# Will this change to a Trainium2 kernel pass its check?

The kernel runs 3 model parts in a row (persimmon, moonl, qwen317) on the 8 cores of one Trainium2 chip. It is written with Tile and Bass and kept as a source tree under src/, which a build step joins into one file. The check builds it, runs it in the instruction-level simulator with the race detector on, and compares the outputs with a reference. The source before the change passes.

## The change

~~~diff
--- a/src/common/job.py
+++ b/src/common/job.py
@@ -13,7 +13,7 @@
         self.early, self.late = tc.alloc_semaphore("section_open"), tc.alloc_semaphore("section_result")
         self.stream = Stream(self, depth=12)
         self.exchange = Exchange(self)
-        self.rank, self.rank_on_act = self.sp.partition_id(), self.act.partition_id()
+        self.rank = self.sp.partition_id()
         self.done, self.results, self.sends = None, [], 0
     @contextmanager
     def section(self):
--- a/src/persimmon/norm_in.py
+++ b/src/persimmon/norm_in.py
@@ -1,47 +1,52 @@
 from concourse import mybir
 from src.common.flip import flip_rows
 from src.common.norms import layer_stats, part_stats
-from src.common.order import hold
+from src.common.order import Ring, Slot, hold
 from src.persimmon.config import BLOCKS, EPS
 Op, Act = mybir.AluOpType, mybir.ActivationFunctionType
-ROWS = 48
-ON_ACT = (2, 5, 8, 11, 14)
-def columns(job):
+ON_ACT = (2, 3, 4, 5)
+def columns(job, landed):
     m = job.mem
     job.touch(m.norm_cols16, m.norm_cols)
-    hold(job.dve, *job.norm_cols_marks)
+    hold(job.dve, landed)
     job.norm_cols_ready = job.V.tick(job.dve.tensor_copy(m.norm_cols[:], m.norm_cols16[:]))
-def norm_half(job, half, arrived):
-    m, dve = job.mem, job.dve
-    x, out = getattr(m, f"rows{half}"), getattr(m, f"normed{half}")
-    job.touch(x, out, m.room)
-    hold(dve, *arrived)
-    parts = [(i, x[:, 512 * i : 512 * i + 512]) for i in range(4)]
-    last = part_stats(job, parts, m.room[:ROWS, :])
-    mean, scale, ready = layer_stats(job, last, EPS, m.room[:ROWS, :])
-    hold(dve, ready)
-    return job.V.tick(dve.tensor_scalar(out[:], x[:], mean, scale, Op.subtract, Op.mult))
-def flip_half(job, half, normed, banks):
-    m = job.mem
-    src, out = getattr(m, f"normed{half}"), getattr(m, f"firstT{half}")
-    job.touch(src, m.norm_cols)
-    hold(job.dve, job.norm_cols_ready)
-    hold(job.act, job.norm_cols_ready)
-    block = lambda k: src[:].rearrange("p (c k) -> p k c", k=BLOCKS)[:, k, :]
-    gain, bias = (lambda k: m.norm_cols[:, 0, k : k + 1]), (lambda k: m.norm_cols[:, 1, k : k + 1])
-    marks, _ = flip_rows(job, block, ROWS, BLOCKS, banks, out, gain, bias, (normed, job.tables_ready))
-    job.result([out], marks)
-def arrange(job, half):
-    m, marks = job.mem, []
-    src = getattr(m, f"first{half}")
-    job.touch(m.hT)
-    for k in range(BLOCKS):
-        dst = m.hT[:, k, 384 * half : 384 * half + 384].rearrange("p (t r i) -> p r t i", t=3, r=8)
-        part = src[:, :, k, :].rearrange("p r (t i) -> p r t i", i=16)
-        if k in ON_ACT:
-            marks.append(job.A.tick(job.act.activation(dst, part, Act.Copy)))
+class Entry:
+    def __init__(self, job):
+        m = job.mem
+        self.job, self.rooms, self.rows = job, Ring([Slot(m.room), Slot(m.room2)]), Ring([Slot(m.normed0), Slot(m.normed1)])
+        self.tile, self.flipped = {}, {}
+    def stats(self, t):
+        job, room, x = self.job, self.rooms.next(), getattr(self.job.mem, f"input{t}")
+        job.touch(room.t, x)
+        hold(job.dve, job.x_marks[t], room.free)
+        self.tile[t] = x, room, part_stats(job, [(i, x[:, 512 * i : 512 * i + 512]) for i in range(4)], room.t[:])
+    def root(self, t):
+        x, room, last = self.tile[t]
+        self.tile[t] = x, room, layer_stats(self.job, last, EPS, room.t[:])
+    def norm(self, t):
+        job, act, dve = self.job, self.job.act, self.job.dve
+        (x, room, (mean, scale, ready)), rows = self.tile[t], self.rows.next()
+        job.touch(rows.t)
+        if t in ON_ACT:
+            shift = room.t[:, 28:29]
+            hold(dve, ready)
+            shifted = job.V.tick(dve.tensor_scalar(shift, mean, scale, -1.0, Op.mult, Op.mult))
+            hold(act, shifted, rows.free)
+            room.free = job.A.tick(act.activation(rows.t[:], x[:], Act.Identity, bias=shift, scale=scale))
         else:
-            marks.append(job.V.tick(job.dve.tensor_copy(dst, part)))
-    job.result([src], [marks[-1], marks[-2]])
-    return marks
+            hold(dve, ready, rows.free)
+            room.free = job.V.tick(dve.tensor_scalar(rows.t[:], x[:], mean, scale, Op.subtract, Op.mult))
+        self.tile[t] = rows, room.free
+    def flip(self, t, banks):
+        job, m, (rows, normed) = self.job, self.job.mem, self.tile[t]
+        job.touch(m.norm_cols, m.hT, rows.t)
+        if t == 0:
+            hold(job.dve, job.norm_cols_ready)
+            hold(job.act, job.norm_cols_ready)
+        blocks = rows.t[:].rearrange("p (c k) -> p k c", k=BLOCKS)
+        out = m.hT[:, :, 128 * t : 128 * t + 128]
+        gain, bias = (lambda k: m.norm_cols[:, 0, k : k + 1]), (lambda k: m.norm_cols[:, 1, k : k + 1])
+        marks, rows.free = flip_rows(job, lambda k: blocks[:, k, :], 128, BLOCKS, banks, out, gain, bias, (normed, job.tables_ready))
+        self.flipped[t] = [marks[0]] * (BLOCKS // 2) + [marks[1]] * (BLOCKS // 2)
+        return rows.free
 
--- a/src/persimmon/opening.py
+++ b/src/persimmon/opening.py
@@ -7,47 +7,36 @@
 class Opening:
     def __init__(self, job):
         m = self.mem = job.mem
-        self.job = job
-        job.touch(m.rows0, m.rows1)
-        batches = [Batch(job, engine, f"own_rows{half}") for half, engine in enumerate((job.sp, job.act))]
-        for j in range(3):
-            for half, batch in enumerate(batches):
-                plan.load_own_rows(job, half, j, batch)
-        self.own = [[b.landed()] for b in batches]
-        plan.load_norm_columns(job)
-        job.wqkv_marks = [[], []]
+        self.job, job.x_marks, job.wqkv_marks = job, [], [[], []]
+        plan.load_tile(job, 0)
         plan.load_projections(job, 0)
+        plan.load_tile(job, 1)
         plan.load_projections(job, 1)
+        for t in range(2, 6):
+            plan.load_tile(job, t)
         tables.load(job)
-        self.rows, self.angles = Batch(job, job.act, "rows_landed"), Batch(job, job.act, "angles_landed")
+        columns, self.rows, self.angles = (Batch(job, job.act, f"{n}_landed") for n in ("columns", "rows", "angles"))
+        plan.load_norm_columns(job, columns)
         plan.load_rows(job, self.rows, self.angles)
+        plan.load_own_rows(job)
+        plan.load_weights(job)
         job.act.preload_act_table_set("natural_log_exp_and_others")
         norms.constants(job)
+        tables.cast(job)
+        norm_in.columns(job, columns.landed())
         job.v_marks, job.qkT_marks = [None] * 6, [None] * 6
         clear(job)
-        self.rotation, self.sets, self.full, self.flipped = Rotation(job), {}, {}, {}
-    def norm(self, half):
-        job, m = self.job, self.mem
-        normed = norm_in.norm_half(job, half, self.own[half])
-        if not half:
-            tables.cast(job)
-            norm_in.columns(job)
-        norm_in.flip_half(job, half, normed, m.banks[4:6] if half else m.banks[6:8])
+        self.entry, self.rotation, self.sets, self.full = norm_in.Entry(job), Rotation(job), {}, {}
     def spread(self, vectors):
         tables.vectors(self.job, vectors)
-        spread_rows(self.job, self.rows.landed(), self.angles.landed(), self.mem.banks[6:8])
+        spread_rows(self.job, self.rows.landed(), self.angles.landed(), self.banks(2))
         turn_tables(self.job)
-    def arrange(self, half):
-        marks = norm_in.arrange(self.job, half)
-        if half:
-            plan.load_weights(self.job, marks[-2:])
-        self.flipped.update(dict.fromkeys(range(3 * half, 3 * half + 3), marks))
     def banks(self, t):
         return (self.mem.banks[t], self.mem.banks[3 + t]) if t < 3 else (self.mem.banks[1], self.mem.banks[3])
-    def all(self, t):
-        self.full[t] = project(self.job, t, self.flipped[t], *self.banks(t))
+    def part(self, t, blocks):
+        self.full[t] = project(self.job, t, self.entry.flipped[t], *self.banks(t), blocks)
     def quarter(self, t, i):
-        self.full[t] = project(self.job, t, self.flipped[t], *self.banks(t), range(4 * i, 4 * i + 4))
+        self.part(t, range(4 * i, 4 * i + 4))
     def begin(self, t):
         self.sets[t] = self.rotation.begin(t, self.full[t], *self.banks(t))
     def measure(self, t):
@@ -56,22 +45,42 @@
         self.rotation.finish(self.sets[t])
     def flip(self, t, bank):
         self.rotation.flip(t, self.sets[t], self.mem.banks[bank])
+    def enter(self, t):
+        return self.entry.flip(t, self.mem.banks[6:8])
+    def ready(self, t):
+        self.entry.root(t)
+        self.entry.norm(t)
+        if t < 5:
+            self.entry.stats(t + 1)
+    def around(self, t):
+        self.part(t, range(0, 8))
+        self.enter(t + 1)
+        self.part(t, range(8, 16))
     def projections(self, vectors):
-        self.arrange(0)
-        self.all(0)
+        self.entry.stats(0)
+        self.ready(0)
+        self.enter(0)
+        self.ready(1)
+        self.around(0)
         self.spread(vectors)
+        self.ready(2)
         self.begin(0)
-        self.all(1)
-        self.arrange(1)
+        self.around(1)
+        self.ready(3)
         self.measure(0)
         self.begin(1)
         self.finish(0)
-        self.all(2)
+        self.around(2)
+        self.ready(4)
         self.measure(1)
         self.begin(2)
         self.finish(1)
         self.flip(0, 7)
         tables.columns(self.job, self.mem.banks[6])
+        self.enter(4)
+        self.ready(5)
+    def last_tile(self):
+        plan.load_down(self.job, [self.enter(5)])
     def close(self):
         plan.load_bias_rows(self.job, [self.sets[5].summed, self.sets[5].ready])
         plan.load_base(self.job, [self.full[5]])
--- a/src/persimmon/plan.py
+++ b/src/persimmon/plan.py
@@ -10,8 +10,8 @@
 VECTORS = [f"persimmon_{n}" for n in ("g_m", "b_m", "b_up")]
 def place(mem):
     put = mem.place
-    put("first0", (128, 8, 16, 48), BF16, 0, (0, 0))
-    put("first1", (128, 8, 16, 48), BF16, 12288, (0, 0))
+    for t in range(6):
+        put(f"input{t}", (128, 2048), BF16, 4096 * t, (0, 0))
     put("gathered0", (128, 8, 16, 32), BF16, 24576, (1, 4))
     put("gathered1", (128, 8, 16, 16), BF16, 32768, (1, 4))
     put("gathered2", (128, 8, 16, 48), BF16, 36864, (1, 4))
@@ -21,7 +21,7 @@
     put("wqkv", (128, 3, 16, 256), BF16, 49152, (0, 0))
     put("wup", (128, 16, 1024), BF16, 73728, (0, 4))
     put("wdn0", (128, 2, 2048), BF16, 106496, (3, 6))
-    put("wdn1", (128, 6, 2048), BF16, 114688, (0, 6))
+    put("wdn1", (128, 6, 2048), BF16, 114688, (0.5, 6))
     put("qz", (128, 4, 768), BF16, 106496, (0, 2))
     put("wo", (128, 2, 2048), BF16, 139264, (0, 2))
     put("kT", (128, 2, 768), BF16, 147456, (1, 2))
@@ -42,8 +42,8 @@
     put("norm_cols16", (128, 2, 16), BF16, 179968, (0, 0))
     put("norm_cols", (128, 2, 16), F32, 180032, (0, 0))
     put("qkv_bias", (128, 768), BF16, 195072, (0.5, 0.5))
-    put("normed0", (48, 2048), BF16, 147456, (0, 0))
-    put("normed1", (48, 2048), BF16, 173056, (0, 0))
+    put("normed0", (128, 2048), BF16, 131072, (0, 0))
+    put("normed1", (128, 2048), BF16, 135168, (0, 0))
     put("table32", (128, 608), F32, 181248, (0, 0))
     put("vec_rows", (128, 128), BF16, 186048, (0, 0))
     put("base0", (49, 2048), BF16, 49152, (1, 2))
@@ -54,8 +54,6 @@
     attend.place(mem, "p_", 173056, (1, 2))
     for i in range(3):
         put(f"send{i}", (128, 2048), BF16, 181248 + 4096 * i, (1, 10))
-    put("firstT0", (128, 16, 48), BF16, 193536, (0, 0))
-    put("firstT1", (128, 16, 48), BF16, 195072, (0, 0))
     put("flipped0", (128, 16, 32), BF16, 193536, (1, 4))
     put("flipped1", (128, 16, 16), BF16, 194560, (1, 4))
     put("flipped2", (128, 16, 48), BF16, 195072, (1, 4))
@@ -70,11 +68,15 @@
     put("room", (128, 32), F32, 210528, (0, 11))
     put("room2", (128, 32), F32, 210656, (0, 11))
     put("eps", (128, 2), F32, 210784, (0, 11))
-def load_norm_columns(job):
+def load_tile(job, t):
+    x = getattr(job.mem, f"input{t}")
+    job.touch(x)
+    job.x_marks.append(job.stream.load(x[:], job.ins["persimmon_x"][128 * t : 128 * t + 128, :]))
+def load_norm_columns(job, batch):
     m, ins = job.mem, job.ins
     job.touch(m.norm_cols16)
-    cols = ((j, ins[f"persimmon_{n}"].rearrange("(p k) -> p k", k=16)) for j, n in enumerate(("g_a", "b_a")))
-    job.norm_cols_marks = [job.stream.load(m.norm_cols16[:, j, :], src) for j, src in cols]
+    for j, n in enumerate(("g_a", "b_a")):
+        batch.load(m.norm_cols16[:, j, :], ins[f"persimmon_{n}"].rearrange("(p k) -> p k", k=16))
 def load_projections(job, part):
     m, ks = job.mem, slice(8 * part, 8 * part + 8)
     job.touch(m.wqkv)
@@ -90,23 +92,31 @@
         at += src.shape[1]
     for j, n in enumerate(("cos", "sin")):
         angles.load(m.angles[:, j], ins[f"persimmon_{n}"].rearrange("(t p) c -> p t c", p=128))
-def load_weights(job, after):
+def load_weights(job):
     m, ins, load = job.mem, job.ins, job.stream.load
-    job.touch(m.wo, m.wup, m.wdn1)
+    job.touch(m.wo, m.wup)
     wo = ins["persimmon_w_o"].rearrange("(k p) c -> p k c", p=128)
-    job.wo_marks = [load(m.wo[:, k, :], wo[:, k, :], after) for k in range(2)]
+    job.wo_marks = [load(m.wo[:, k, :], wo[:, k, :]) for k in range(2)]
     wup = ins["persimmon_w_up"].rearrange("(k p) c -> p k c", p=128)
     job.wup_marks = [load(m.wup[:, 4 * k : 4 * k + 4, :], wup[:, 4 * k : 4 * k + 4, :]) for k in range(4)]
-    wdn = ins["persimmon_w_down"].rearrange("(k p) c -> p k c", p=128)
-    job.wdn_marks = [load(m.wdn1[:, 2 * k - 2 : 2 * k, :], wdn[:, 2 * k : 2 * k + 2, :]) for k in range(1, 4)]
+def load_down(job, after):
+    m = job.mem
+    job.touch(m.wdn1)
+    wdn = job.ins["persimmon_w_down"].rearrange("(k p) c -> p k c", p=128)
+    parts = ((m.wdn1[:, 2 * k - 2 : 2 * k, :], wdn[:, 2 * k : 2 * k + 2, :]) for k in range(1, 4))
+    job.wdn_marks = [job.stream.load(dst, src, after) for dst, src in parts]
 def load_down_rest(job, after):
     job.touch(job.mem.wdn0)
     wdn = job.ins["persimmon_w_down"].rearrange("(k p) c -> p k c", p=128)
     job.wdn_marks.append(job.stream.load(job.mem.wdn0[:], wdn[:, :2, :], after))
-def load_own_rows(job, half, j, batch):
-    rows, first = getattr(job.mem, f"rows{half}"), job.rank if batch.engine is job.sp else job.rank_on_act
-    row = first * 16 + 128 * (3 * half + j)
-    batch.load(rows[16 * j : 16 * j + 16, :], job.ins["persimmon_x"][bass.ds(row, 16), :])
+def load_own_rows(job):
+    m = job.mem
+    job.touch(m.rows0, m.rows1)
+    job.own_marks = [[], []]
+    for t in range(6):
+        rows, j = getattr(m, f"rows{t // 3}"), t % 3
+        src = job.ins["persimmon_x"][bass.ds(job.rank * 16 + 128 * t, 16), :]
+        job.own_marks[t // 3].append(job.stream.load(rows[16 * j : 16 * j + 16, :], src))
 def load_base(job, after):
     m, ins = job.mem, job.ins
     job.touch(m.base0)
--- a/src/persimmon/program.py
+++ b/src/persimmon/program.py
@@ -3,27 +3,22 @@
 from src.persimmon import attention, middle, mlp
 from src.persimmon.opening import Opening
 def opening(job, vectors):
-    m, x, waiting = job.mem, job.exchange, []
+    waiting = []
     def step():
         done = next(steps)
         if done:
             job.result([done[1]], done[2])
             waiting.append(done[:2])
-    with x.block([m.first0[:], m.first1[:]], sends=2):
-        with job.section():
-            first = Opening(job)
-            first.norm(0)
-        x.gather(m.first0[:], m.firstT0[:])
-        with job.section():
-            first.norm(1)
-        x.gather(m.first1[:], m.firstT1[:])
     with job.section():
+        first = Opening(job)
         first.projections(vectors)
         steps = attention.begin(job).tiles(range(6), job.send_rows)
         advance(steps, 2)
         for t in (3, 4, 5):
             for i in range(4):
                 first.quarter(t, i)
+                if (t, i) == (3, 0):
+                    first.last_tile()
                 step()
                 if i == 0:
                     first.flip(t - 2, 7)
@@ -40,9 +35,9 @@
         step()
         first.flip(5, 7)
         first.close()
-    return first.own, steps, waiting
-def attention_and_up(job, own, steps, waiting, begun, raised):
-    m, x = job.mem, job.exchange
+    return steps, waiting
+def attention_and_up(job, steps, waiting, begun, raised):
+    m, x, own = job.mem, job.exchange, job.own_marks
     received = m.numbered("recv", range(6))
     def sums(group, n, bank):
         return middle.sum_rows(job, group, own[0], Ring([m.banks[bank]]), range(n, n + 1), True)
~~~

## Review

The diff moves the opening's tiles in src/persimmon/plan.py: input0 to input5 replace first0 and first1, and normed0 and normed1 move to 131072 and 135168. Which tiles share those bytes, and over which phases, according to the placement lines of plan.py?

~~~text
$ cat -n src/persimmon/plan.py | sed -n '1,80p'
1	import concourse.bass as bass
2	from src.common import attend
3	from src.common.arena import BF16, F32
4	EIGHT = ("core_a", "core_b", "hbm")
5	SHARDS = {
6	    **{f"persimmon_w_{n}": (None, EIGHT) for n in ("q", "k", "v", "up")},
7	    **{f"persimmon_b_{n}": (EIGHT,) for n in ("q", "k", "v", "up")},
8	    **{f"persimmon_w_{n}": (EIGHT, None) for n in ("o", "down")},
9	}
10	VECTORS = [f"persimmon_{n}" for n in ("g_m", "b_m", "b_up")]
11	def place(mem):
12	    put = mem.place
13	    put("first0", (128, 8, 16, 48), BF16, 0, (0, 0))
14	    put("first1", (128, 8, 16, 48), BF16, 12288, (0, 0))
15	    put("gathered0", (128, 8, 16, 32), BF16, 24576, (1, 4))
16	    put("gathered1", (128, 8, 16, 16), BF16, 32768, (1, 4))
17	    put("gathered2", (128, 8, 16, 48), BF16, 36864, (1, 4))
18	    put("hT", (128, 16, 768), BF16, 24576, (0, 0))
19	    for i in range(6):
20	        put(f"recv{i}", (128, 2048), BF16, 4096 * i, (1, 11))
21	    put("wqkv", (128, 3, 16, 256), BF16, 49152, (0, 0))
22	    put("wup", (128, 16, 1024), BF16, 73728, (0, 4))
23	    put("wdn0", (128, 2, 2048), BF16, 106496, (3, 6))
24	    put("wdn1", (128, 6, 2048), BF16, 114688, (0, 6))
25	    put("qz", (128, 4, 768), BF16, 106496, (0, 2))
26	    put("wo", (128, 2, 2048), BF16, 139264, (0, 2))
27	    put("kT", (128, 2, 768), BF16, 147456, (1, 2))
28	    put("v", (128, 6, 256), BF16, 153600, (0, 2))
29	    put("hidT", (128, 8, 6, 128), BF16, 139264, (3, 6))
30	    for i in range(2):
31	        put(f"qk{i}", (128, 8, 64), F32, 156672 + 2048 * i, (0, 0))
32	        put(f"turned{i}", (128, 8, 64), F32, 160768 + 2048 * i, (0, 0))
33	        put(f"squares{i}", (128, 8, 64), F32, 164864 + 2048 * i, (0, 0))
34	        put(f"crossed{i}", (128, 8, 32), F32, 168960 + 1024 * i, (0, 0))
35	        put(f"qkr{i}", (128, 512), BF16, 171008 + 1024 * i, (0, 0))
36	        put(f"qk_sums{i}", (128, 16), F32, 180288 + 64 * i, (0, 1))
37	    put("turn_a", (128, 6, 2, 64), F32, 206432, (0.5, 0.5))
38	    put("turn_b", (128, 6, 2, 32), F32, 193536, (0.5, 0.5))
39	    put("angles", (128, 2, 6, 16), BF16, 177792, (0, 0))
40	    put("head_gain", (128, 2, 64), F32, 183744, (0, 0))
41	    put("small_rows", (1, 896), BF16, 184256, (0, 0))
42	    put("norm_cols16", (128, 2, 16), BF16, 179968, (0, 0))
43	    put("norm_cols", (128, 2, 16), F32, 180032, (0, 0))
44	    put("qkv_bias", (128, 768), BF16, 195072, (0.5, 0.5))
45	    put("normed0", (48, 2048), BF16, 147456, (0, 0))
46	    put("normed1", (48, 2048), BF16, 173056, (0, 0))
47	    put("table32", (128, 608), F32, 181248, (0, 0))
48	    put("vec_rows", (128, 128), BF16, 186048, (0, 0))
49	    put("base0", (49, 2048), BF16, 49152, (1, 2))
50	    put("res0", (48, 2048), F32, 156672, (1, 5))
51	    put("res1", (48, 2048), F32, 164864, (1, 7))
52	    for i in range(2):
53	        put(f"relu{i}", (128, 384), F32, 151552 + 1536 * i, (3, 4))
54	    attend.place(mem, "p_", 173056, (1, 2))
55	    for i in range(3):
56	        put(f"send{i}", (128, 2048), BF16, 181248 + 4096 * i, (1, 10))
57	    put("firstT0", (128, 16, 48), BF16, 193536, (0, 0))
58	    put("firstT1", (128, 16, 48), BF16, 195072, (0, 0))
59	    put("flipped0", (128, 16, 32), BF16, 193536, (1, 4))
60	    put("flipped1", (128, 16, 16), BF16, 194560, (1, 4))
61	    put("flipped2", (128, 16, 48), BF16, 195072, (1, 4))
62	    put("rows0", (48, 2048), BF16, 196608, (0, 11))
63	    put("rows1", (48, 2048), BF16, 200704, (0, 11))
64	    for t, at in enumerate((98304, 102400, 173056, 177152, 24576, 28672)):
65	        put(f"page{t}", (128, 2048), BF16, at, (9, 9) if t < 2 else (10, 10))
66	    put("table16", (128, 608), BF16, 204800, (0, 11))
67	    put("vec_cols", (128, 128), F32, 212032, (0, 11))
68	    put("bias_rows", (33, 2048), BF16, 206432, (1, 7))
69	    put("ones", (33, 128), BF16, 211776, (0, 7))
70	    put("room", (128, 32), F32, 210528, (0, 11))
71	    put("room2", (128, 32), F32, 210656, (0, 11))
72	    put("eps", (128, 2), F32, 210784, (0, 11))
73	def load_norm_columns(job):
74	    m, ins = job.mem, job.ins
75	    job.touch(m.norm_cols16)
76	    cols = ((j, ins[f"persimmon_{n}"].rearrange("(p k) -> p k", k=16)) for j, n in enumerate(("g_a", "b_a")))
77	    job.norm_cols_marks = [job.stream.load(m.norm_cols16[:, j, :], src) for j, src in cols]
78	def load_projections(job, part):
79	    m, ks = job.mem, slice(8 * part, 8 * part + 8)
80	    job.touch(m.wqkv)
~~~

plan.py:24 and the diff put wdn1 at 114688 to 139264, so it contains both new normed tiles; input0 to input5 share bytes with recv0 to recv5 at line 20. Entry.flip and enter(5) depend on flip_rows. Which engines read and write there, and what does its second return value cover?

~~~text
$ cat -n src/common/flip.py | sed -n '1,50p'
1	from concourse import mybir
2	from src.common.order import hold
3	Op, Act = mybir.AluOpType, mybir.ActivationFunctionType
4	def flip_rows(job, block, rows, blocks, banks, out, gain, bias=None, wait=(), keep=slice(None)):
5	    pe, half, marks = job.pe, (blocks + 1) // 2, []
6	    runs = lambda ap: ap.rearrange("p (j i) -> p j i", i=16)
7	    job.touch(job.mem.table16)
8	    hold(pe, *wait)
9	    for which, bank in enumerate(banks):
10	        ks = range(half) if which == 0 else range(half, blocks)
11	        job.touch(bank.pair)
12	        hold(pe, bank.free)
13	        for at, k in enumerate(ks):
14	            last = pe.transpose(bank.b16[:, rows * at : rows * at + rows], block(k), job.ident[:rows, :rows])
15	        full = job.P.tick(last)
16	        hold(job.dve if which else job.act, full)
17	        for at, k in enumerate(ks):
18	            piece, dst = runs(bank.b16[:, rows * at : rows * at + rows])[:, keep], runs(out[:, k, :])
19	            if which == 0:
20	                last = job.act.activation(dst, piece, Act.Identity, bias=bias(k) if bias else 0.0, scale=gain(k))
21	            elif bias:
22	                last = job.dve.tensor_scalar(dst, piece, gain(k), bias(k), Op.mult, Op.add)
23	            else:
24	                last = job.dve.tensor_scalar(dst, piece, gain(k), None, Op.mult)
25	        bank.free = (job.V if which else job.A).tick(last)
26	        marks.append(bank.free)
27	    return marks, full
~~~

flip.py:12-27 orders reuse of a bank by bank.free and returns as full the PE tick after the second bank's transposes. The diff interleaves Entry with Rotation and with project. Which scratch tiles, banks and waits does the rotation in src/persimmon/rotate.py use?

~~~text
$ cat -n src/persimmon/rotate.py | sed -n '1,80p'
1	from concourse import mybir
2	from src.common.norms import inverse_root
3	from src.common.order import Ring, hold
4	from src.persimmon.config import EPS, HEAD, SCALE, TILES, TURN
5	Op, Act = mybir.AluOpType, mybir.ActivationFunctionType
6	AX = mybir.AxisListType
7	PARTS = ((slice(0, TURN), slice(TURN, 2 * TURN), -1.0), (slice(TURN, 2 * TURN), slice(0, TURN), 1.0))
8	def spread_rows(job, landed, angles_landed, banks):
9	    m, pe = job.mem, job.pe
10	    job.touch(m.ones, m.small_rows, m.qkv_bias, m.head_gain, *(b.pair for b in banks))
11	    job.ones_ready = job.V.tick(job.dve.memset(m.ones[:], 1.0))
12	    hold(pe, job.ones_ready, landed)
13	    pe.matmul(banks[0].f32, m.ones[:1, :], m.small_rows[:, :512], start=True, stop=True)
14	    full = job.P.tick(pe.matmul(banks[1].f32[:, :384], m.ones[:1, :], m.small_rows[:, 512:], start=True, stop=True))
15	    hold(job.dve, full)
16	    banks[0].free = job.V.tick(job.dve.tensor_copy(m.qkv_bias[:, :512], banks[0].f32))
17	    hold(job.act, full)
18	    job.act.activation(m.qkv_bias[:, 512:], banks[1].f32[:, :256], Act.Copy)
19	    gains = m.head_gain[:].rearrange("p j e -> p (j e)")
20	    banks[1].free = job.A.tick(job.act.activation(gains, banks[1].f32[:, 256:384], Act.Copy))
21	    job.spread_marks = [banks[0].free, banks[1].free]
22	    job.angles_landed = angles_landed
23	def tables(job):
24	    m, pool, G = job.mem, job.pool, job.G
25	    job.touch(m.turn_a, m.turn_b, m.angles, m.head_gain)
26	    hold(pool, *job.spread_marks, job.angles_landed)
27	    cos, sin = m.angles[:, 0], m.angles[:, 1]
28	    for j, scale in ((0, SCALE), (1, 1.0)):
29	        every = lambda cut: m.head_gain[:, j, cut].unsqueeze(1).broadcast_to([128, TILES, cut.stop - cut.start])
30	        rest = slice(2 * TURN, HEAD)
31	        for to, other, sign in PARTS:
32	            pool.tensor_tensor(m.turn_a[:, :, j, to], cos, every(to), Op.mult)
33	            last = G.tick(pool.tensor_tensor(m.turn_b[:, :, j, to], sin, every(other), Op.mult))
34	            hold(pool, last)
35	            last = G.tick(pool.tensor_scalar(m.turn_b[:, :, j, to], m.turn_b[:, :, j, to], sign * scale, None, Op.mult))
36	        last = G.tick(pool.tensor_copy(m.turn_a[:, :, j, rest], every(rest)))
37	        if scale != 1.0:
38	            hold(pool, last)
39	            last = G.tick(pool.tensor_scalar(m.turn_a[:, :, j, :], m.turn_a[:, :, j, :], scale, None, Op.mult))
40	    job.turn_ready = last
41	def clear(job):
42	    m = job.mem
43	    job.touch(m.qz)
44	    for half in range(2):
45	        other = slice(64 - 64 * half, 128 - 64 * half)
46	        job.q_cleared = job.G.tick(job.pool.memset(m.qz[other, half::2, :], 0.0))
47	        hold(job.pool, job.q_cleared)
48	class Scratch:
49	    def __init__(self, m, i):
50	        self.qk, self.turned, self.squares = (getattr(m, f"{n}{i}") for n in ("qk", "turned", "squares"))
51	        self.crossed, self.qkr, self.sums = (getattr(m, f"{n}{i}") for n in ("crossed", "qkr", "qk_sums"))
52	        self.squared = self.reduced = self.summed = self.flipped = self.ready = None
53	class Rotation:
54	    def __init__(self, job):
55	        self.job, self.sets = job, Ring([Scratch(job.mem, i) for i in range(2)])
56	    def begin(self, t, full, qk_bank, v_bank):
57	        job, m, s = self.job, self.job.mem, self.sets.next()
58	        dve, act, pool = job.dve, job.act, job.pool
59	        job.touch(m.qkv_bias, m.v, m.turn_a, m.turn_b, qk_bank.pair, v_bank.pair)
60	        job.touch(s.qk, s.turned, s.squares, s.crossed)
61	        hold(dve, full, s.squared, s.summed, *job.spread_marks)
62	        flat = s.qk[:].rearrange("p h e -> p (h e)")
63	        qk = qk_bank.free = job.V.tick(dve.tensor_tensor(flat, qk_bank.f32, m.qkv_bias[:, :512], Op.add))
64	        hold(act, qk, s.reduced)
65	        s.squared = job.A.tick(act.activation(s.squares[:], s.qk[:], Act.Square))
66	        v_bank.free = job.V.tick(dve.tensor_tensor(m.v[:, t, :], v_bank.f32[:, :256], m.qkv_bias[:, 512:], Op.add))
67	        job.v_marks[t] = v_bank.free
68	        four = lambda ap: ap.rearrange("p (j h) e -> p j h e", j=2)
69	        spread = lambda ap: ap.unsqueeze(2).broadcast_to([128, 2, 4, ap.shape[-1]])
70	        hold(pool, qk, job.turn_ready, s.ready)
71	        turned = job.G.tick(pool.tensor_tensor(four(s.turned[:]), four(s.qk[:]), spread(m.turn_a[:, t]), Op.mult))
72	        for to, other, _ in PARTS:
73	            crossed = four(s.crossed[:, :, to])
74	            last = job.G.tick(pool.tensor_tensor(crossed, four(s.qk[:, :, other]), spread(m.turn_b[:, t, :, to]), Op.mult))
75	        hold(pool, turned, last)
76	        both = s.turned[:, :, : 2 * TURN]
77	        s.summed = job.G.tick(pool.tensor_tensor(both, both, s.crossed[:], Op.add))
78	        return s
79	    def measure(self, s):
80	        job, dve = self.job, self.job.dve
~~~

rotate.py:8-22 writes banks[2] and banks[5] under the diff's self.banks(2), frees them by DVE and Activation ticks, and lines 61-67 name no room tile. Which lines define Stream, Batch, Ring, hold and project, and where is room still used?

~~~text
$ grep -rnE 'class |def (hold|project|part_stats|layer_stats|load|landed|touch|result|place|inverse_root)\b|m(em)?\.room|rank_on_act|\.rank\b|x_marks|wdn_marks|norm_cols_marks|wo_marks' src
src/ending.py:45:    with job.tc.If(job.rank < 1):
src/ending.py:61:    with job.tc.If(job.rank < 1):
src/ending.py:75:    with job.tc.If(job.rank < 1):
src/ending.py:80:    with job.tc.If(job.rank < 1):
src/handover.py:22:            copies, _ = mlp.down(job, t, out, banks, (job.up_ready, *job.wdn_marks))
src/qwen317/project.py:6:def project(job, bank):
src/qwen317/plan.py:9:def place(mem):
src/moonl/mlp.py:6:class GateUp:
src/moonl/project.py:31:class Projection:
src/moonl/plan.py:15:def place(mem):
src/moonl/plan.py:71:    odd = job.rank % 2
src/moonl/plan.py:86:            own = src[bass.ds(job.rank * 16 + 128 * t, 16), :]
src/moonl/plan.py:91:    m, odd = job.mem, job.rank % 2
src/moonl/enter.py:9:    dve, V, room, src = job.dve, job.V, job.mem.room, src[part, :]
src/moonl/enter.py:11:    job.touch(job.mem.room, job.mem.room3)
src/moonl/enter.py:17:    out = job.mem.room3[part, 0:1]
src/moonl/enter.py:20:    room, src, out = job.mem.room3, src[part, :], normed[part, :]
src/moonl/enter.py:26:    job.touch(normed, job.mem.room3)
src/moonl/enter.py:28:    scales = job.mem.room3[part, 1:2]
src/moonl/enter.py:42:    lat, room, spin = m.latn, m.room3, m.lat32
src/moonl/attention.py:5:class View:
src/moonl/middle.py:28:        both = m.room3[:48, :]
src/moonl/program.py:3:class Steps:
src/common/arena.py:7:class Bank:
src/common/arena.py:13:class Arena:
src/common/arena.py:19:    def place(self, name, shape, dtype, at, phases):
src/common/stream.py:2:class Stream:
src/common/stream.py:6:    def load(self, dst, src, after=()):
src/common/stream.py:14:class Batch:
src/common/stream.py:17:    def load(self, dst, src):
src/common/stream.py:20:    def landed(self):
src/common/tables.py:10:def load(job):
src/common/order.py:2:class Mark(NamedTuple):
src/common/order.py:5:class Clock:
src/common/order.py:14:def hold(engine, *marks):
src/common/order.py:18:class Ring:
src/common/order.py:24:class Slot:
src/common/exchange.py:6:class Exchange:
src/common/job.py:6:class Job:
src/common/job.py:16:        self.rank, self.rank_on_act = self.sp.partition_id(), self.act.partition_id()
(75 lines in all)
~~~

The diff changes src/common/job.py, where depth=12 for the Stream is set. How do touch, result and section work in that file?

~~~text
$ cat -n src/common/job.py | sed -n '1,80p'
1	from contextlib import contextmanager
2	from src.common.arena import Arena
3	from src.common.exchange import Exchange
4	from src.common.order import Clock, hold
5	from src.common.stream import Stream
6	class Job:
7	    def __init__(self, tc, ins, outs):
8	        self.tc, self.nc, self.ins, self.outs = tc, tc.nc, ins, outs
9	        nc = tc.nc
10	        self.pe, self.dve, self.act, self.pool, self.sp = nc.tensor, nc.vector, nc.scalar, nc.gpsimd, nc.sync
11	        self.P, self.V, self.A, self.G = (Clock(tc, f"{n}_count") for n in ("pe", "dve", "act", "pool"))
12	        self.mem = Arena(nc)
13	        self.early, self.late = tc.alloc_semaphore("section_open"), tc.alloc_semaphore("section_result")
14	        self.stream = Stream(self, depth=12)
15	        self.exchange = Exchange(self)
16	        self.rank, self.rank_on_act = self.sp.partition_id(), self.act.partition_id()
17	        self.done, self.results, self.sends = None, [], 0
18	    @contextmanager
19	    def section(self):
20	        self.done, self.results = {(self.early, 1): [], (self.late, 1): []}, []
21	        with self.tc.tile_critical(done=self.done):
22	            self.pe.nop().then_inc(self.early, 1)
23	            yield
24	            hold(self.pool, *self.results)
25	            self.pool.nop().then_inc(self.late, 1)
26	        self.done = None
27	    def send_rows(self):
28	        self.sends = self.sends % 3 + 1
29	        return getattr(self.mem, f"send{self.sends - 1}")
30	    def touch(self, *tensors):
31	        listed = self.done[self.early, 1]
32	        for t in tensors:
33	            if all(t.name != x.name for x in listed):
34	                listed.append(t[:])
35	    def result(self, tensors, marks):
36	        self.done[self.late, 1] += [t[:] for t in tensors]
37	        self.results += marks
~~~

The grep pointed to src/common/arena.py, stream.py and order.py but did not show persimmon's project function or the statistics functions. job.py:18-37 shows that order inside a section comes from explicit holds. What do phases mean in arena.py, and is any shared byte accepted or refused there?

~~~text
$ cat -n src/common/arena.py | sed -n '1,70p'
1	from concourse import mybir
2	from src.common.order import Ring
3	F32, BF16 = mybir.dt.float32, mybir.dt.bfloat16
4	SIZE = {F32: 4, BF16: 2}
5	BASE = 16512
6	BYTES = 212736
7	class Bank:
8	    def __init__(self, pair, half):
9	        self.pair = pair
10	        self.f32 = pair[:, 512 * half : 512 * half + 512]
11	        self.b16 = self.f32.bitcast(BF16)
12	        self.free = None
13	class Arena:
14	    def __init__(self, nc):
15	        self.nc, self.placed, self.mem = nc, [], {}
16	        self.slab = nc.alloc_sbuf_tensor("slab", [128, BYTES], mybir.dt.uint8)
17	        self.pairs = [nc.alloc_psum_tensor(f"pair{i}", [128, 1024], F32) for i in range(4)]
18	        self.banks = [Bank(self.pairs[i // 2], i % 2) for i in range(8)]
19	    def place(self, name, shape, dtype, at, phases):
20	        size = SIZE[dtype]
21	        for n in shape[1:]:
22	            size *= n
23	        assert at % 32 == 0 and at + size <= BYTES, (name, at, size)
24	        for other, lo, hi, first, last in self.placed:
25	            apart = at >= hi or lo >= at + size or phases[0] > last or first > phases[1]
26	            assert apart, f"{name} at {at}+{size} meets {other} at {lo}..{hi}"
27	        self.placed.append((name, at, at + size, *phases))
28	        self.mem[name] = self.nc.alloc_sbuf_tensor_at(name, list(shape), dtype, offset=BASE + at)
29	        return self.mem[name]
30	    def __getattr__(self, name):
31	        return self.__dict__["mem"][name]
32	    def numbered(self, name, numbers):
33	        return [self.mem[f"{name}{i}"] for i in numbers]
34	    def ring(self, *numbers):
35	        return Ring(self.banks[i] for i in numbers)
~~~

arena.py:24-26 refuses overlap only within the phase labels, so it cannot see execution order. Plan.py:42-43 labels norm_cols16 and norm_cols as phase 0, yet the diff reads norm_cols in enter(5), after attention starts; plan.py:54 places attention tiles from 173056. Which offsets and sizes does attend.place give?

~~~text
$ grep -rnE . src/common/attend.py
1:from concourse import mybir
2:from src.common.arena import BF16, F32
3:from src.common.order import Ring, Slot, hold
4:Op, Act = mybir.AluOpType, mybir.ActivationFunctionType
5:AX = mybir.AxisListType
6:def place(mem, prefix, at, phases):
7:    for i in range(2):
8:        mem.place(f"{prefix}probs{i}", (128, 768), BF16, at + 1536 * i, phases)
9:        mem.place(f"{prefix}probsT{i}", (128, 768), BF16, at + 3072 + 1536 * i, phases)
10:        mem.place(f"{prefix}mixT{i}", (128, 256), BF16, at + 6144 + 512 * i, phases)
11:    mem.place(f"{prefix}soft_room", (128, 8), F32, at + 7168, phases)
12:def advance(steps, n):
13:    for _ in range(n):
14:        assert next(steps) is None
15:def finish(steps):
16:    while (done := next(steps)) is None:
17:        pass
18:    return done
19:class Unit:
20:    def __init__(self, tile, head):
21:        self.tile, self.head, self.keys = tile, head, 128 * (tile + 1)
22:class Attention:
23:    def __init__(self, job, view):
24:        m = job.mem
25:        self.job, self.view = job, view
26:        self.score_banks = Ring([m.banks[0:2], m.banks[2:4]])
27:        self.flip_banks, self.mix_bank = m.ring(4, 5), m.banks[6]
28:        self.out_banks, self.late_banks = m.ring(7), m.ring(7, 0, 1, 2, 3)
29:        pair = lambda name: Ring([Slot(getattr(m, f"{view.prefix}{name}{i}")) for i in range(2)])
30:        self.probs, self.flips, self.mixes = pair("probs"), pair("probsT"), pair("mixT")
31:        self.room = getattr(m, f"{view.prefix}soft_room")
32:        self.rooms = Ring([self.room[:, 2 * i : 2 * i + 2] for i in range(4)])
33:        self.chunks, self.copies = [], []
34:    def tiles(self, tiles, send):
35:        units = [Unit(t, h) for t in tiles for h in range(self.view.heads)]
36:        n = len(units)
37:        for i in range(-2, n + 1):
38:            if i + 2 < n:
39:                self.scores(units[i + 2])
40:            if 0 <= i + 1 < n:
(130 lines in all)
~~~

attend.py:6-11 with plan.py:54 puts mixT1 at 173056+6144+512=179712 to 180224, which contains norm_cols at 180032 to 180160. In the attention generator of attend.py, at which step is mixT1 first written, on which engine, and does that stand before or after the norm_cols reads of enter(5)?

~~~text
$ cat -n src/common/attend.py | sed -n '34,113p'
34	    def tiles(self, tiles, send):
35	        units = [Unit(t, h) for t in tiles for h in range(self.view.heads)]
36	        n = len(units)
37	        for i in range(-2, n + 1):
38	            if i + 2 < n:
39	                self.scores(units[i + 2])
40	            if 0 <= i + 1 < n:
41	                self.soften(units[i + 1])
42	            done = [self.output(self.out_banks)] if len(self.chunks) > 1 and self.view.chunks_a_step > 1 else []
43	            if 0 <= i < n:
44	                self.flip(units[i])
45	            if i >= 1:
46	                self.mix(units[i - 1])
47	            if self.chunks:
48	                done.append(self.output(self.out_banks))
49	            if i >= 1 and units[i - 1].head == self.view.heads - 1:
50	                self.collect(units[i - 1], send())
51	            yield done[-1] if done else None
52	        while self.chunks:
53	            yield self.output(self.late_banks)
54	    def scores(self, u):
55	        job, pe = self.job, self.job.pe
56	        banks = self.score_banks.next()
57	        u.pair, u.banks = banks[0].pair, banks if u.keys > 512 else banks[:1]
58	        job.touch(u.pair, job.mem.table16, *self.view.operands[0])
59	        hold(pe, *(b.free for b in u.banks), *self.view.score_marks(u.tile))
60	        for start in range(0, u.keys, 512):
61	            stop = min(start + 512, u.keys)
62	            terms = self.view.score_terms(u.head, u.tile, slice(start, stop))
63	            for j, (q, k) in enumerate(terms):
64	                ends = stop < u.keys and j == len(terms) - 1
65	                pe.matmul(u.pair[:, start:stop], q, k, start=j == 0, stop=ends)
66	        u.scored = job.P.tick(pe.matmul(u.pair[:, u.keys - 128 : u.keys], job.ident, job.causal, start=False, stop=True))
67	    def soften(self, u):
68	        job = self.job
69	        u.probs, room = self.probs.next(), self.rooms.next()
70	        top, u.total = room[:, 0:1], room[:, 1:2]
71	        job.touch(u.pair, self.room, u.probs.t)
72	        u.p, s = u.probs.t[:, : u.keys], u.pair[:, : u.keys]
73	        hold(job.dve, u.scored)
74	        maxed = job.V.tick(job.dve.tensor_reduce(top, s, AX.X, Op.max, negate=True))
75	        hold(job.act, maxed, u.probs.free)
76	        u.exped = job.A.tick(job.act.activation(u.p, s, Act.Exp, bias=top, accum_out=u.total))
77	        for bank in u.banks:
78	            bank.free = u.exped
79	    def flip(self, u):
80	        job, dve, pe = self.job, self.job.dve, self.job.pe
81	        hold(dve, u.exped)
82	        inverted = job.V.tick(dve.reciprocal(u.total, u.total))
83	        hold(dve, inverted)
84	        ready = job.V.tick(dve.tensor_scalar(u.p, u.p, u.total, None, Op.mult))
85	        u.bank = self.flip_banks.next()
86	        job.touch(u.bank.pair, self.room, u.probs.t, job.mem.table16)
87	        hold(pe, ready, u.bank.free)
88	        for k in range(u.tile + 1):
89	            cut = slice(128 * k, 128 * k + 128)
90	            last = pe.transpose(u.bank.b16[:, cut], u.p[:, cut], job.ident)
91	        u.probs.free = u.turned = job.P.tick(last)
92	    def mix(self, u):
93	        job, pe, view = self.job, self.job.pe, self.view
94	        u.flips = self.flips.next()
95	        job.touch(u.flips.t, self.mix_bank.pair, u.bank.pair, *view.operands[1])
96	        hold(job.dve, u.turned, u.flips.free)
97	        u.bank.free = job.V.tick(job.dve.tensor_copy(u.flips.t[:, : u.keys], u.bank.b16[:, : u.keys]))
98	        hold(pe, u.bank.free, *view.value_marks(u.tile))
99	        if u.head == 0:
100	            hold(pe, self.mix_bank.free)
101	        rows, cols = view.mix_place(u.head)
102	        for k in range(u.tile + 1):
103	            flipped = u.flips.t[:, 128 * k : 128 * k + 128]
104	            last = pe.matmul(self.mix_bank.f32[rows, cols], view.values(u.head, k), flipped, start=k == 0, stop=k == u.tile)
105	        u.flips.free = u.mixed = job.P.tick(last)
106	    def collect(self, u, out):
107	        job, slot = self.job, self.mixes.next()
108	        job.touch(slot.t, self.mix_bank.pair)
109	        hold(job.act, u.mixed, slot.free)
110	        self.mix_bank.free = job.A.tick(job.act.activation(slot.t[:], self.mix_bank.f32[:, :256], Act.Copy))
111	        self.chunks = [(u.tile, slot, self.mix_bank.free, out, n) for n in range(self.view.chunks)]
112	    def output(self, banks):
113	        job, pe, view = self.job, self.job.pe, self.view
~~~

attend.py:34-51 and 106-110 show that mixT1 is written by Activation in the second collect, later in program order than enter(5). The open hazards are bank 6 in tables.columns, the bank waits of spread and project, room column 28, Stream reuse and the recv bytes. Which waits does src/common/tables.py hold for its banks and loads?

~~~text
$ grep -rnE . src/common/tables.py
1:import numpy as np
2:from src.common.arena import BF16, F32
3:from src.common.order import hold
4:from src.common.stream import Batch
5:P = 128
6:OUT_OF_SIGHT = -1e30
7:SEL = 80
8:SWAP = 2 * P + 2 * SEL + 16
9:OWN = SWAP + P
10:def load(job):
11:    table = np.zeros((P, OWN + 48), np.float32)
12:    table[:, :P] = np.eye(P)
13:    table[:, P : 2 * P] = np.where(np.arange(P)[:, None] >= np.arange(P)[None, :], 0.0, OUT_OF_SIGHT)
14:    table[np.arange(P), 2 * P + SEL + np.arange(P) % 16] = 1.0
15:    table[np.arange(P), SWAP + (np.arange(P) ^ 32)] = 1.0
16:    table[:48, OWN:], table[48, OWN:] = np.eye(48), 1.0
17:    source = job.nc.inline_tensor(table, name="tables")
18:    batch = Batch(job, job.act, "tables_landed")
19:    batch.load(job.mem.table32[:], source[:, :])
20:    job.table_landed = batch.landed()
21:def cast(job):
22:    m = job.mem
23:    job.touch(m.table32, m.table16)
24:    hold(job.dve, job.table_landed)
25:    job.tables_ready = job.V.tick(job.dve.tensor_copy(m.table16[:], m.table32[:]))
26:    job.ident = m.table16[:, :P]
27:    job.causal = m.table16[:, P : 2 * P]
28:def adder(job, tile, rows):
29:    start = 2 * P + SEL - 16 * tile
30:    return job.mem.table16[:, start : start + rows]
31:def own(job, rows):
32:    return job.mem.table16[:49, OWN : OWN + rows]
33:def swap(job):
34:    return job.mem.table16[:, SWAP : SWAP + P]
35:def vectors(job, names):
36:    m, at, first = job.mem, 0, {}
37:    job.touch(m.vec_rows)
38:    batch = Batch(job, job.act, "vectors_landed")
39:    for name in names:
40:        src = job.ins[name]
(54 lines in all)
~~~

tables.py:21-27 covers table16 by tables_ready, but its matched lines end at 40 before columns. That hazard on bank 6 stays open beside room column 28, the Stream slots and the recv handshake. Which lines of src/common beyond attend.py wait, increment a semaphore, index the room or use a bank?

~~~text
$ grep -rnE 'vec_cols|bank\.free = job|bn_|room\[|depth|then_inc|wait_|^    hold\(|^        hold\(engine|self\.sems|room, |def (columns|part_stats|layer_stats|inverse_root|block|open|gather)' src/common
src/common/flip.py:8:    hold(pe, *wait)
src/common/products.py:6:    hold(pe, *wait)
src/common/products.py:16:            bank.free = job.V.tick(job.dve.tensor_copy(out[:, cut], bank.f32[:tokens, :]))
src/common/products.py:19:            bank.free = job.A.tick(job.act.activation(out[:, cut], bank.f32[:tokens, :], Act.Copy))
src/common/stream.py:3:    def __init__(self, job, depth):
src/common/stream.py:4:        self.job, self.depth, self.count = job, depth, 0
src/common/stream.py:5:        self.sems = [job.tc.alloc_semaphore(f"load{i}") for i in range(depth)]
src/common/stream.py:7:        sp, lap, sem = self.job.sp, self.count // self.depth, self.sems[self.count % self.depth]
src/common/stream.py:9:            sp.wait_ge(sem, 16 * lap)
src/common/stream.py:11:        sp.dma_start(dst, src).then_inc(sem, 16)
src/common/stream.py:18:        self.engine.dma_start(dst, src).then_inc(self.sem, 16)
src/common/tables.py:24:    hold(job.dve, job.table_landed)
src/common/tables.py:45:def columns(job, bank):
src/common/tables.py:47:    job.touch(m.vec_rows, m.vec_cols, bank.pair)
src/common/tables.py:48:    hold(job.pe, job.tables_ready, job.vec_landed, bank.free)
src/common/tables.py:50:    hold(job.dve, flipped)
src/common/tables.py:51:    bank.free = job.cols_ready = job.V.tick(job.dve.tensor_copy(m.vec_cols[:, :n], bank.b16[:, :n]))
src/common/tables.py:54:    return job.mem.vec_cols[:, at : at + 1]
src/common/order.py:9:        inst.then_inc(self.sem, 1)
src/common/order.py:17:            engine.wait_ge(m.sem, m.n)
src/common/fold.py:22:            bank.free = job.A.tick(job.act.activation(out[part, cut], bank.f32[part, :], Act.Copy))
src/common/fold.py:24:            bank.free = job.V.tick(dve.tensor_tensor(out[part, cut], bank.f32[part, :], base[part, cut], Op.add))
src/common/exchange.py:10:    def block(self, buffers, sends):
src/common/exchange.py:18:        self.call.wait_inc(sem, count, acquire=[dst])
src/common/exchange.py:21:    def gather(self, dst, src):
src/common/exchange.py:39:                self.call.wait_inc(sem, count, acquire=[page[:] for page, _ in pages])
src/common/job.py:14:        self.stream = Stream(self, depth=12)
src/common/job.py:22:            self.pe.nop().then_inc(self.early, 1)
src/common/job.py:25:            self.pool.nop().then_inc(self.late, 1)
src/common/attend.py:32:        self.rooms = Ring([self.room[:, 2 * i : 2 * i + 2] for i in range(4)])
src/common/attend.py:70:        top, u.total = room[:, 0:1], room[:, 1:2]
src/common/attend.py:71:        job.touch(u.pair, self.room, u.probs.t)
src/common/attend.py:86:        job.touch(u.bank.pair, self.room, u.probs.t, job.mem.table16)
src/common/attend.py:97:        u.bank.free = job.V.tick(job.dve.tensor_copy(u.flips.t[:, : u.keys], u.bank.b16[:, : u.keys]))
src/common/attend.py:110:        self.mix_bank.free = job.A.tick(job.act.activation(slot.t[:], self.mix_bank.f32[:, :256], Act.Copy))
src/common/attend.py:123:            bank.free = job.V.tick(job.dve.tensor_copy(out[:, cut], bank.f32))
src/common/attend.py:126:            bank.free = job.A.tick(job.act.activation(out[:, cut], bank.f32, Act.Copy))
src/common/norms.py:9:def inverse_root(job, out, src, scale, eps, ready, first=0):
src/common/norms.py:12:    hold(act, ready, job.eps_ready)
src/common/norms.py:15:    hold(act, last)
(46 lines in all)
~~~

tables.py:48 holds bank.free, which closes bank 6 in columns; stream.py:7-11 waits on the earlier lap before reusing a slot. Still open are room column 28, the projection waits and the recv handshake, pointed to by norms.py and exchange.py:10-39. Which room columns do the statistics write, and which call acquires buffers?

~~~text
$ grep -rnE 'self\.call|acquire|release|def gather|def block|sends|buffers|def (part|layer)_|bn_|stats|mean|first|room\[|room,| eps|spare|[^a-z]part[^_a-z].*room' src/common
src/common/arena.py:24:        for other, lo, hi, first, last in self.placed:
src/common/arena.py:25:            apart = at >= hi or lo >= at + size or phases[0] > last or first > phases[1]
src/common/tables.py:36:    m, at, first = job.mem, 0, {}
src/common/tables.py:43:        first[name], at = at, at + n
src/common/tables.py:44:    job.vec_first, job.vec_count, job.vec_landed = first, at, batch.landed()
src/common/tables.py:53:    at = job.vec_first[name] + k
src/common/fold.py:5:def fold(job, received, rows, chunks, banks, base, out, bias=None, first_row=0, by_act=None):
src/common/fold.py:6:    pe, dve, marks, part = job.pe, job.dve, [], slice(first_row, rows)
src/common/fold.py:17:            first, ends = not (bias or by_act) and at == 0, at == len(received) - 1
src/common/fold.py:18:            last = pe.matmul(bank.f32[:rows, :], adder(job, j, rows), tile[:, cut], start=first, stop=ends)
src/common/exchange.py:8:        self.job, self.call, self.used = job, None, 0
src/common/exchange.py:10:    def block(self, buffers, sends):
src/common/exchange.py:11:        with self.job.tc.collective(replica_groups=ALL, sems=sends, shared_outs=buffers) as self.call:
src/common/exchange.py:15:        sem = self.call.sems[self.used]
src/common/exchange.py:17:        count = self.call.remote_dma_broadcast_einops(dst, src, remote_sem=sem, **pattern)
src/common/exchange.py:18:        self.call.wait_inc(sem, count, acquire=[dst])
src/common/exchange.py:21:    def gather(self, dst, src):
src/common/exchange.py:25:    def to_first(self, pages):
src/common/exchange.py:26:        sem = self.call.sems[self.used]
src/common/exchange.py:30:            first = arm.logical - rank
src/common/exchange.py:35:                    self.call.remote_dma(page[16 * rank : 16 * rank + 16, :], rows, remote_sem=sem, **to)
src/common/exchange.py:37:                masks = [get_cc_xor_peer_info(first + r, r).peer_dma_mask for r in range(1, CORES)]
src/common/exchange.py:39:                self.call.wait_inc(sem, count, acquire=[page[:] for page, _ in pages])
src/common/job.py:17:        self.done, self.results, self.sends = None, [], 0
src/common/job.py:28:        self.sends = self.sends % 3 + 1
src/common/job.py:29:        return getattr(self.mem, f"send{self.sends - 1}")
src/common/attend.py:32:        self.rooms = Ring([self.room[:, 2 * i : 2 * i + 2] for i in range(4)])
src/common/attend.py:70:        top, u.total = room[:, 0:1], room[:, 1:2]
src/common/attend.py:71:        job.touch(u.pair, self.room, u.probs.t)
src/common/attend.py:86:        job.touch(u.bank.pair, self.room, u.probs.t, job.mem.table16)
src/common/norms.py:7:    for eps, at in EPS.items():
src/common/norms.py:8:        job.eps_ready = job.V.tick(job.dve.memset(job.mem.eps[:, at : at + 1], eps))
src/common/norms.py:9:def inverse_root(job, out, src, scale, eps, ready, first=0):
src/common/norms.py:13:    bias = job.mem.eps[first : first + out.shape[0], EPS[eps] : EPS[eps] + 1]
src/common/norms.py:17:def part_stats(job, parts, room):
src/common/norms.py:19:        last = job.V.tick(job.dve.bn_stats(room[:, 6 * i : 6 * i + 6], part))
src/common/norms.py:21:def layer_stats(job, last, eps, room, first=0):
src/common/norms.py:24:    last = V.tick(dve.bn_aggr(room[:, 24:26], room[:, :24]))
src/common/norms.py:25:    return room[:, 24:25], room[:, 26:27], inverse_root(job, room[:, 26:27], room[:, 25:26], 1.0, eps, last, first)
~~~

norms.py:19-25 write room columns 0 to 26, so shift at column 28 is free; exchange.py:11-18 hands the buffers to the collective and shows no engine, so recv stays open. Do the projection and rotation flip lines of src/persimmon wait for bank.free?

~~~text
$ grep -rnE 'def project|wqkv|[a-z_]+\.free|hold\((job\.)?pe|in blocks|blocks\b.*=|rank_on_act|own\b|attention_and_up|opening\(|import .*(project|plan)|start=|flipped\[|s\.flipped' src/persimmon
src/persimmon/tail.py:9:    hold(job.pe, job.bias_row_marks[1], job.ones_ready)
src/persimmon/opening.py:3:from src.persimmon import norm_in, plan
src/persimmon/opening.py:4:from src.persimmon.qkv import project
src/persimmon/opening.py:16:        self.own = [[b.landed()] for b in batches]
src/persimmon/opening.py:18:        job.wqkv_marks = [[], []]
src/persimmon/opening.py:31:        normed = norm_in.norm_half(job, half, self.own[half])
src/persimmon/opening.py:48:        self.full[t] = project(self.job, t, self.flipped[t], *self.banks(t))
src/persimmon/opening.py:50:        self.full[t] = project(self.job, t, self.flipped[t], *self.banks(t), range(4 * i, 4 * i + 4))
src/persimmon/opening.py:59:    def projections(self, vectors):
src/persimmon/mlp.py:16:                hold(pe, job.wup_marks[k // 4])
src/persimmon/mlp.py:18:            last = pe.matmul(out, w, tokens[:, :, k, :], start=k == 0, stop=k == BLOCKS - 1)
src/persimmon/mlp.py:24:        hold(act, full, slot.free)
src/persimmon/mlp.py:26:        bank.free = job.A.tick(act.activation(slot.t[:, :width], bank.f32[:, :width], Act.Relu, bias=bias))
src/persimmon/mlp.py:27:        hold(dve, bank.free)
src/persimmon/mlp.py:30:        self.ready = slot.free = job.V.tick(dve.tensor_tensor(out, src, src, Op.mult))
src/persimmon/mlp.py:35:        hold(job.pe, bank.free)
src/persimmon/mlp.py:53:def down(job, tile, out, banks, wait, chunks=range(WIDTH // 512)):
src/persimmon/plan.py:8:    **{f"persimmon_w_{n}": (EIGHT, None) for n in ("o", "down")},
src/persimmon/plan.py:21:    put("wqkv", (128, 3, 16, 256), BF16, 49152, (0, 0))
src/persimmon/plan.py:80:    job.touch(m.wqkv)
src/persimmon/plan.py:83:        job.wqkv_marks[part].append(job.stream.load(m.wqkv[:, j, ks, :], w[:, ks, :]))
src/persimmon/plan.py:100:    wdn = ins["persimmon_w_down"].rearrange("(k p) c -> p k c", p=128)
src/persimmon/plan.py:104:    wdn = job.ins["persimmon_w_down"].rearrange("(k p) c -> p k c", p=128)
src/persimmon/plan.py:107:    rows, first = getattr(job.mem, f"rows{half}"), job.rank if batch.engine is job.sp else job.rank_on_act
src/persimmon/plan.py:119:    for row, n in ((0, "b_o"), (32, "b_down")):
src/persimmon/middle.py:7:from src.common.tables import own as own_selection
src/persimmon/middle.py:16:def sum_rows(job, group, own, banks, chunks, by_act=False):
src/persimmon/middle.py:22:        hold(job.pe, *job.base_marks)
src/persimmon/middle.py:26:        hold(job.pe, job.bias_row_marks[0], job.ones_ready)
src/persimmon/middle.py:27:        hold(job.dve, *own)
src/persimmon/program.py:5:def opening(job, vectors):
src/persimmon/program.py:43:    return first.own, steps, waiting
src/persimmon/program.py:44:def attention_and_up(job, own, steps, waiting, begun, raised):
src/persimmon/program.py:48:        return middle.sum_rows(job, group, own[0], Ring([m.banks[bank]]), range(n, n + 1), True)
src/persimmon/program.py:101:            measured = measure(2, n, middle.sum_rows(job, 2, own[1], banks, range(n, n + 1)))
src/persimmon/rotate.py:12:    hold(pe, job.ones_ready, landed)
src/persimmon/rotate.py:13:    pe.matmul(banks[0].f32, m.ones[:1, :], m.small_rows[:, :512], start=True, stop=True)
src/persimmon/rotate.py:14:    full = job.P.tick(pe.matmul(banks[1].f32[:, :384], m.ones[:1, :], m.small_rows[:, 512:], start=True, stop=True))
src/persimmon/rotate.py:63:        qk = qk_bank.free = job.V.tick(dve.tensor_tensor(flat, qk_bank.f32, m.qkv_bias[:, :512], Op.add))
src/persimmon/rotate.py:66:        v_bank.free = job.V.tick(dve.tensor_tensor(m.v[:, t, :], v_bank.f32[:, :256], m.qkv_bias[:, 512:], Op.add))
(56 lines in all)
~~~

The last lines did not show the body of project in src/persimmon/qkv.py or the rotation's flip wait, since the list was cut at 40 of 56 lines. Both stay open together with the engine behind the collective. Does the changed kernel pass the check with those hazards weighed as unlikely?

## Verdict

1. The change normalizes six full tiles on each core, removes two gathers, moves spread to banks[2] and banks[5], and puts the opening into one section.
2. normed0 and normed1 (131072 to 139264) lie inside wdn1 (114688 to 139264). load_down waits on enter(5), the PE tick after both transposes in flip.py:12-15, later in PE order than those of tile 4. Closed.
3. Room reuse: stats holds room.free, set by the reading engine; norms.py:19-25 uses columns 0 to 26, and shift uses column 28. Closed.
4. norm_cols (180032 to 180160) lies in mixT1 (179712 to 180224). attend.py:34-51 and 106-110 write mixT1 in the second collect, after more than the two steps advanced before enter(5). Its PE input needs DVE work queued behind the flip. Closed.
5. Banks 6 and 7: flip.py:12 and tables.py:48 hold bank.free. The rotation flip on bank 7 was not read. spread (rotate.py:12-14) holds no bank.free, but banks(0) and banks(1) use 0, 3, 1 and 4, so banks 2 and 5 are fresh; project(2) likely waits for the frees. Open, small.
6. stream.py:7-11 waits for the prior lap; load_down waits on earlier work, so no cycle was seen.
7. recv over input weighs most: input is touched but no longer a result, and the collective's engine was not read. Open; the pool's late nop holding the results (job.py:24-25) likely orders it.

Forecast: passes.

## The check

~~~text
tile_stack_persimmon_moonl_qwen317.py: 43 modules, 2175 lines
Relative error of output 0 in the simulator: 3.857e-03
Relative error of output 1 in the simulator: 5.337e-03
Relative error of output 2 in the simulator: 5.160e-03
1 passed
~~~

## What the pass rests on

The check passed with relative errors of at most 5.337e-03, so no open hazard fired; that does not show why. The new normed0 and normed1 lie inside wdn1, guarded by the mark that enter(5) gives to load_down. Does the kernel fail when that mark is taken away and program order stays the same?

The after mark of load_down is the PE tick following the transposes of tile 5. All three wdn1 loads on the sync engine wait for it; the third (131072 to 139264) is the one that would overwrite normed0 (131072 to 135168) and normed1 (135168 to 139264) while DVE or Activation still writes them and PE still reads them. The Stream's lap waits cover earlier loads and order none of these accesses. Without the mark the loads can run early, and the kernel should fail with a data race between a wdn1 load and a normed tile.

~~~diff
--- a/src/persimmon/opening.py
+++ b/src/persimmon/opening.py
@@ -80,7 +80,8 @@
         self.enter(4)
         self.ready(5)
     def last_tile(self):
-        plan.load_down(self.job, [self.enter(5)])
+        self.enter(5)
+        plan.load_down(self.job, [])
     def close(self):
         plan.load_bias_rows(self.job, [self.sets[5].summed, self.sets[5].ready])
         plan.load_base(self.job, [self.full[5]])
~~~

The build should succeed and the simulator run should stop with a RaceCondition on bytes shared by wdn1 and normed0 or normed1; a conflicting-read message for a normed tile is the less likely outcome.

~~~text
tile_stack_persimmon_moonl_qwen317.py: 43 modules, 2176 lines
E   concourse.bass_interp.WorkerRaceCondition: Worker process crashed during simulation: 1 (exit code 1), 2 (exit code 1), 3 (exit code 1), 4 (exit code 1), 5 (exit code 1), 6 (exit code 1), 7 (exit code 1), 8 (exit code 1)
E   Worker 1 raised bass_rust.RaceCondition: Single-core race (core 0)
E   WRITE(timed_kernel/wdn1_115) without proper synchronization with prior op READ(timed_kernel/normed0_141) which is PE instruction #168, but this WRITE is only synchronized with PE instructions through #0. The current op is SDMA packets on HWDGE queue of SP (qSPDynamicHW) engines 0,1,2,3,4,5,6,7,8,9,10,11,12,13,14,15 (#26 on engine 0).
E   Prior Instruction I-862 :  PE Matmult wait:S[dve_count]>=55 out=[dt.bfloat16@pair3_set:[[2048, 128], [1, 128]]] in=[dt.bfloat16@timed_kernel/table16_171_set:[[608, 128], [1, 128]], dt.bfloat16@timed_kernel/normed0_141_set:[[2048, 128], [16, 128]]] start_tensor_calc=True stop_tensor_calc=True is_transpose=True tile_size=(128, 128) tile_position=(0, 0)  layer=timed_kernel
E   Current Instruction I-983 :  SP DMACopy wait:S[load2]>=32 out=[dt.bfloat16@timed_kernel/wdn1_115_set+8192:[[12288, 128], [2048, 2], [1, 2048]]] in=[dt.bfloat16@persimmon_w_down_set+1572864:[[2048, 128], [262144, 2], [1, 2048]]] queue=qSPDynamicHW mode=Copy oob_is_err=True cce_op=AluOpType.bypass single_packet=False ant_dge_precooked=True  update:S[load2]+=16 layer=timed_kernel
E   Prior READ AP: PhysicalAccessPattern(ap=[[2048, 128], [16, 128]], offset=0, dtype=dt.bfloat16, dynamic_ap_info=None, memref='timed_kernel/normed0_141', memsetref='timed_kernel/normed0_141_set', shape_register=None, bass_ap=None)
E   Current WRITE AP: PhysicalAccessPattern(ap=[[12288, 128], [2048, 2], [1, 2048]], offset=8192, dtype=dt.bfloat16, dynamic_ap_info=None, memref='timed_kernel/wdn1_115', memsetref='timed_kernel/wdn1_115_set', shape_register=None, bass_ap=None)
E   Shadow view of prior READ:40
E   Shadow view of current WRITE:403
E   Prior Instruction Traceback:
E     File "test_sim_stack_persimmon_moonl_qwen317.py", line 1161, in test_tile_stack_persimmon_moonl_qwen317
E       _rtest()
E     File "test_sim_stack_persimmon_moonl_qwen317.py", line 867, in test_tile_stack_persimmon_moonl_qwen317
E       _ret = tile_stack_persimmon_moonl_qwen317_kernel(tc, ins, outs)
E     File "src/main.py:9, in tile_stack_persimmon_moonl_qwen317_kernel
E       schedule__run(common_job__Job(tc, ins, outs))
E     File "src/schedule.py:23, in schedule__run
E       opened = persimmon_program__opening(job, schedule__VECTORS)
E     File "src/persimmon/program.py:14, in persimmon_program__opening
E       first.projections(vectors)
E     File "src/persimmon/opening.py:80, in projections
E       self.enter(4)
E     File "src/persimmon/opening.py:49, in enter
E       return self.entry.flip(t, self.mem.banks[6:8])
E     File "src/persimmon/norm_in.py:49, in flip
E       marks, rows.free = common_flip__flip_rows(job, lambda k: blocks[:, k, :], 128, persimmon_config__BLOCKS, banks, out, gain, bias, (normed, job.tables_ready))
E     File "src/common/flip.py:14, in common_flip__flip_rows
E       last = pe.transpose(bank.b16[:, rows * at : rows * at + rows], block(k), job.ident[:rows, :rows])
E   Current Instruction Traceback:
E     File "test_sim_stack_persimmon_moonl_qwen317.py", line 1161, in test_tile_stack_persimmon_moonl_qwen317
E       _rtest()
E     File "test_sim_stack_persimmon_moonl_qwen317.py", line 867, in test_tile_stack_persimmon_moonl_qwen317
E       _ret = tile_stack_persimmon_moonl_qwen317_kernel(tc, ins, outs)
E     File "src/main.py:9, in tile_stack_persimmon_moonl_qwen317_kernel
E       schedule__run(common_job__Job(tc, ins, outs))
E     File "src/schedule.py:23, in schedule__run
E       opened = persimmon_program__opening(job, schedule__VECTORS)
E     File "src/persimmon/program.py:21, in persimmon_program__opening
E       first.last_tile()
E     File "src/persimmon/opening.py:84, in last_tile
...
E     File "src/common/stream.py:11, in load
E       sp.dma_start(dst, src).then_inc(sem, 16)
E   caused by RuntimeError: in instruction I-983: OpDebugInfo(OpDebugInfoData { op_name: None, tensorizer_id: None, filename: Some("tile_stack_persimmon_moonl_qwen317.py"), lineno: Some(121), bass_funcname: Some("common_stream__Stream.load"), kernel_name: Some("test_tile_stack_persimmon_moonl_qwen317:timed_kernel"), 
E   (The other workers' errors are in this exception's `raised`, and on stderr.)
1 failed
~~~

## Why

The changed kernel places normed0 (131072 to 135168) and normed1 (135168 to 139264) under the third wdn1 load. In src/persimmon/opening.py, last_tile passes load_down the mark from enter(5), the PE tick that src/common/flip.py takes after the second bank's transposes, behind those of tile 4 on PE. With the mark the check passed; with only the mark removed, a RaceCondition named that load on SP's queue against a PE read of normed0 from enter(4), although the load waited for load2 to reach 32. The runs do not isolate the normed1 overlap, the bank waits or the order of recv after input. To carry away: here the phase labels let wdn1 share bytes with normed0; the load without the PE mark raced with the PE read, and the version holding it for that mark passed.

Read before the verdict: src/persimmon/plan.py:1-80, src/common/flip.py:1-50, src/persimmon/rotate.py:1-80, src/common/job.py:1-80, src/common/arena.py:1-70, src/common/attend.py:34-113.
